# Will this change to a Trainium2 kernel pass its check?

The kernel runs 3 model parts in a row (sana, mpt1b, qwenmoe) on the 8 cores of one Trainium2 chip. It is written with Tile and Bass and kept as a source tree under src/, which a build step joins into one file. The check builds it, runs it in the instruction-level simulator with the race detector on, and compares the outputs with a reference. The source before the change passes.

## The change

~~~diff
--- a/src/common/consts.py
+++ b/src/common/consts.py
@@ -15,18 +15,19 @@
     "eps": ("keep", 832, (P, 4), F32),
     "vecs": ("keep", 864, (ROWS, P), BF),
     "smask": ("keep", 1120, (P, 132), BF),
+    "delta": ("keep", 17504, (P, 16, 16), BF),
+    "pick": ("keep", 18016, (P, 16), BF),
+    "tables": ("work", 27808, (P, 532), F32),
 }
 EPS = (1e-5, 1e-6, -0.5)
 def tables(k):
-    heads = np.arange(P) // 32
-    same = heads[:, None] == heads[None, :]
-    mask = np.concatenate([same, heads[:, None] == np.arange(4)[None, :]], axis=1)
-    k.table["eye"] = k.nc.inline_tensor(np.eye(P, dtype=np.float32), name="eye")
-    k.table["smask"] = k.nc.inline_tensor(mask.astype(np.float32), name="smask")
+    heads, one = np.arange(P) // 32, np.eye(16)
+    same = np.concatenate([heads[:, None] == heads[None, :], heads[:, None] == np.arange(4)[None, :]], axis=1)
+    columns = [np.eye(P), same, np.tile(one.reshape(1, -1), (P, 1)), np.tile(one, (8, 1))]
+    k.table["tables"] = k.nc.inline_tensor(np.concatenate(columns, axis=1).astype(np.float32), name="tables")
 def load(k):
     nc, b = k.nc, k.buf
-    nc.gpsimd.dma_start(out=b["ident"][:], in_=k.table["eye"][:, :]).then_inc(k.sem("ident"), 16)
-    nc.gpsimd.dma_start(out=b["smask"][:], in_=k.table["smask"][:, :]).then_inc(k.sem("smask"), 16)
+    nc.scalar.dma_start(out=b["tables"][:], in_=k.table["tables"][:, :]).then_inc(k.sem("tables"), 16)
     nc.vector.memset(b["vecs"][:], 0.0).then_inc(k.sem("const"), 1)
     nc.vector.memset(b["ones"][:], 1.0).then_inc(k.sem("const"), 1)
     for i, e in enumerate(EPS):
@@ -40,9 +41,17 @@
             parts.append((b["vecs"][row + whole : row + whole + 1, 0 : length % P], source[whole * P : length].unsqueeze(0)))
         for out, in_ in parts:
             nc.scalar.dma_start(out=out, in_=in_).then_inc(k.sem("vecs"), 16)
+def cast_tables(k):
+    nc, b = k.nc, k.buf
+    nc.vector.wait_ge(k.sem("tables"), 16)
+    at = 0
+    for name, width in (("ident", P), ("smask", 132), ("delta", 256), ("pick", 16)):
+        out = b[name][:].rearrange("p a c -> p (a c)") if name == "delta" else b[name][:]
+        nc.vector.tensor_copy(out, b["tables"][:, at : at + width]).then_inc(k.sem("cast"), 1)
+        at += width
 def turn_vectors(k):
     nc, b = k.nc, k.buf
-    nc.tensor.wait_ge(k.sem("ident"), 16)
+    nc.tensor.wait_ge(k.sem("cast"), 1)
     nc.tensor.wait_ge(k.sem("vecs"), 16 * VECTOR_PARTS)
     bank = k.bank[SIDE][:].bitcast(BF)
     flip(nc, bank, [b["vecs"][:, :]], b["ident"]).then_inc(k.full[SIDE], 1)
--- a/src/common/pe.py
+++ b/src/common/pe.py
@@ -1,3 +1,4 @@
+from src.common.arena import SIDE
 def chain(nc, out, pairs, first=True, close=True):
     for i, (lhsT, rhs) in enumerate(pairs):
         last = nc.tensor.matmul(out, lhsT, rhs, start=first and i == 0, stop=close and i == len(pairs) - 1)
@@ -7,4 +8,8 @@
         rows, w = block.shape[0], block.shape[1]
         last = nc.tensor.transpose(bank[0:w, j * pitch : j * pitch + rows], block, ident[0:rows, 0:rows])
     return last
+def warm(k, n, uses):
+    k.nc.tensor.wait_ge(k.free[SIDE], uses)
+    for _ in range(n):
+        k.nc.tensor.matmul(k.bank[SIDE][:, 0:128], k.buf["ident"][:], k.buf["ident"][:], start=True, stop=True)
 
--- a/src/common/section.py
+++ b/src/common/section.py
@@ -6,12 +6,14 @@
             self.used = (*self.used, name)
         return super().__getitem__(name)
 @contextmanager
-def section(k, name):
+def section(k, name, apart=()):
     end = k.sem("done." + name)
     k.buf.used = ()
     done = {(end, 1): []}
     with k.tc.tile_critical(name=name, done=done):
         yield
         k.nc.gpsimd.nop().then_inc(end, 1)
-        done[(end, 1)] += [k.buf[n][:] for n in k.buf.used]
+        done[(end, 1)] += [k.buf[n][:] for n in k.buf.used if n not in apart]
+        for n in apart:
+            done[(k.sem("done." + n), 1)] = [k.buf[n][:]]
 
--- a/src/mpt1b/ln_in.py
+++ b/src/mpt1b/ln_in.py
@@ -6,10 +6,9 @@
 OTHER = ((range(0, 5), True), (range(5, 10), True), (range(10, 16), False))
 NORM = ln_rows.RowNorm("mln", 512, 0, LN_IN, (FIRST, OTHER, OTHER), DIM, G_A, None)
 def _rows(k, i):
-    return k.buf["y0"][:, i + 1].rearrange("p r c -> p (r c)")[:, 0:DIM]
+    return k.buf[f"y0_{i + 1}"][:].rearrange("p r c -> p (r c)")[:, 0:DIM]
 def keep_residual(k, i):
-    rows = k.buf["y0"][:, i + 1].rearrange("p r c -> p (r c)")
-    k.nc.sync.wait_ge(arrival(k, "y0", i + 1), 16)
+    rows = k.buf[f"y0_{i + 1}"][:].rearrange("p r c -> p (r c)")
     k.nc.sync.dma_start(out=k.buf["m.res"][:, i, :], in_=rows[:, bass.ds(k.core * COLS, COLS)]).then_inc(k.sem(f"m.res{i}"), 16)
 def measure(k, i):
     k.nc.vector.wait_ge(arrival(k, "y0", i + 1), 16)
@@ -21,4 +20,8 @@
     ln_rows.normalize(k, NORM, i, _rows(k, i), k.buf["m.z"][:, i % 2, :])
 def turn(k, i):
     ln_rows.turn(k, NORM, i, k.buf["m.z"][:, i % 2, :], k.buf["m.h"][:, i])
+def wait_read(k, engine):
+    engine.wait_ge(k.sem("mln_z"), 3)
+    for i in range(3):
+        engine.wait_ge(k.sem(f"m.res{i}"), 16)
 
--- a/src/qwenmoe/attend.py
+++ b/src/qwenmoe/attend.py
@@ -10,10 +10,9 @@
     nc.tensor.wait_ge(k.free[4 + m % 3], m // 3)
     blocks = [b["q.qb"][:, HEAD * h : HEAD * (h + 1)] for h in range(2)]
     flip(nc, bank, blocks, b["ident"], pitch=TOKENS).then_inc(k.full[4 + m % 3], 1)
-    nc.vector.wait_ge(k.sem("delta"), 16)
     nc.vector.wait_ge(k.full[4 + m % 3], m // 3 + 1)
     queries = bank[:, 0:32].rearrange("p (h b) -> p h b", h=2).unsqueeze(3).to_broadcast([P, 2, TOKENS, TOKENS])
-    own = b["q.delta"][:].unsqueeze(1).to_broadcast([P, 2, TOKENS, TOKENS])
+    own = b["delta"][:].unsqueeze(1).to_broadcast([P, 2, TOKENS, TOKENS])
     nc.vector.tensor_tensor(b["q.qm"][:], queries, own, op=ALU.mult).then_inc(k.free[4 + m % 3], 1)
 def score(k):
     nc, b, v, m = k.nc, k.buf, k.sem("att_v"), F_QUERY
@@ -60,7 +59,7 @@
     flip(nc, bank, blocks, b["ident"], pitch=TOKENS).then_inc(k.full[4 + m % 3], 1)
     nc.vector.wait_ge(k.full[4 + m % 3], m // 3 + 1)
     probs = bank[:, 0:64].rearrange("p (g b) -> p g b", g=4).unsqueeze(3).to_broadcast([P, 4, TOKENS, TOKENS])
-    own = b["q.delta"][:].unsqueeze(1).to_broadcast([P, 4, TOKENS, TOKENS])
+    own = b["delta"][:].unsqueeze(1).to_broadcast([P, 4, TOKENS, TOKENS])
     nc.vector.tensor_tensor(b["q.pm"][:], probs, own, op=ALU.mult).then_inc(k.free[4 + m % 3], 1)
 def mix(k):
     nc, b, m, n = k.nc, k.buf, F_PROBS, MIX
--- a/src/qwenmoe/keys.py
+++ b/src/qwenmoe/keys.py
@@ -1,16 +1,7 @@
-import numpy as np
 from src.common.kit import BF, P
 from src.common.pe import flip
 from src.common.stream import filled
-from src.qwenmoe.config import KEYS, TOKENS
-def table(k):
-    one = np.eye(TOKENS, dtype=np.float32)
-    k.table["delta"] = k.nc.inline_tensor(one.reshape(1, -1), name="delta")
-    k.table["pick"] = k.nc.inline_tensor(np.tile(one, (8, 1)), name="pick")
-def load(k):
-    source = k.table["delta"][:, :].to_broadcast([P, TOKENS * TOKENS])
-    k.nc.gpsimd.dma_start(out=k.buf["q.delta"][:].rearrange("p b m -> p (b m)"), in_=source).then_inc(k.sem("delta"), 16)
-    k.nc.gpsimd.dma_start(out=k.buf["q.pick"][:], in_=k.table["pick"][:, :]).then_inc(k.sem("pick"), 16)
+from src.qwenmoe.config import KEYS
 def turn(k, g):
     nc = k.nc
     m, slot = KEYS[g], f"q.K{g // 4}"
--- a/src/qwenmoe/plan.py
+++ b/src/qwenmoe/plan.py
@@ -1,7 +1,7 @@
 from src.common.kit import BF, F32, P
 from src.common.stream import TAIL, narrow
 from src.mpt1b import config as mpt
-from src.qwenmoe.config import CHUNKS, COLS, EXTRA, PAST, QK, ROWS, TOKENS
+from src.qwenmoe.config import CHUNKS, COLS, EXTRA, PAST, QK, ROWS, TOKENS, V
 from src.sana import config as sana
 CORE = ("core_a", "core_b", "hbm")
 SHARDS = {
@@ -10,8 +10,6 @@
     "qwenmoe_k_past": (None, CORE, None, None), "qwenmoe_v_past": (None, CORE, None, None),
 }
 EARLY_BUFFERS = {
-    "q.delta": ("keep", 17504, (P, TOKENS, TOKENS), BF),
-    "q.pick": ("keep", 18016, (P, TOKENS), BF),
     "q.xr": ("ring", TAIL, (TOKENS, 8, COLS), BF),
     "q.xs": ("ring", TAIL + 4096, (ROWS, COLS), BF),
 }
@@ -60,9 +58,9 @@
 def loads(k):
     i, square = k.ins, (CHUNKS, COLS)
     keys = _cache_loads(k, "k", (narrow(0), narrow(1)), (sana.KV + 6, sana.KV + 7))
-    places = {"q": (narrow(10), mpt.V[2]), "k": (narrow(11), mpt.OUT[2]), "v": (("work", 0), mpt.ATTEND[2] + 1)}
+    places = {"q": (("c", 0), None), "k": (("c", 8192), None), "v": (narrow(10), mpt.V[2])}
     first = [(f"q.w{n}", at, square, _chunks(i[f"qwenmoe_w_{n}"][:, :]), after) for n, (at, after) in places.items()]
-    values = _cache_loads(k, "v", (("c", 0), ("c", 8192)), (None, None))
-    last = [("q.wo", narrow(10), square, _chunks(i["qwenmoe_w_o"][:, :]), QK)]
+    values = _cache_loads(k, "v", (("c", 0), ("c", 8192)), (QK, QK))
+    last = [("q.wo", narrow(10), square, _chunks(i["qwenmoe_w_o"][:, :]), V)]
     return keys, first, values + last
 
--- a/src/qwenmoe/rows.py
+++ b/src/qwenmoe/rows.py
@@ -12,7 +12,6 @@
     gather_tokens(k, k.buf["q.parts"][:], k.buf["m.part"][1:ROWS:2, 0, :], arrival(k, "qpart", 0))
 def add_up(k):
     nc, b = k.nc, k.buf
-    nc.tensor.wait_ge(k.sem("pick"), 16)
     nc.tensor.wait_ge(arrival(k, "qx", 0), 16)
     nc.tensor.wait_ge(arrival(k, "qpart", 0), 16)
     residual = b["q.xr"][:].rearrange("t r c -> t (r c)")
@@ -20,7 +19,7 @@
         n, cols = SUM + c, slice(512 * c, 512 * (c + 1))
         acc = k.bank[n % 4][0:TOKENS, :]
         nc.tensor.wait_ge(k.free[n % 4], n // 4)
-        nc.tensor.matmul(acc, b["q.pick"][:], b["q.parts"][:, cols], start=True, stop=False)
+        nc.tensor.matmul(acc, b["pick"][:], b["q.parts"][:, cols], start=True, stop=False)
         nc.tensor.matmul(acc, b["ident"][0:TOKENS, 0:TOKENS], residual[:, cols], start=False, stop=True).then_inc(k.full[n % 4], 1)
         engine, copy = (nc.scalar, nc.scalar.copy) if c % 2 else (nc.vector, nc.vector.tensor_copy)
         engine.wait_ge(k.full[n % 4], n // 4 + 1)
--- a/src/sana/down.py
+++ b/src/sana/down.py
@@ -11,5 +11,9 @@
     nc.vector.wait_ge(k.full[n % 4], n // 4 + 1)
     nc.vector.tensor_tensor(b["ys"][:, t, :], acc, b["x1"][:, t, :], op=ALU.add).then_inc(k.free[n % 4], 1)
     nc.gpsimd.wait_ge(k.free[n % 4], n // 4 + 1)
-    gather_rows(k, b["y0"][:, t], b["ys"][:, t, :], arrival(k, "y0", t))
+    gather_rows(k, b[f"y0_{t}"][:], b["ys"][:, t, :], arrival(k, "y0", t))
+def gathered(k):
+    for t in DOWN_ORDER:
+        k.nc.sync.wait_ge(arrival(k, "y0", t), 16)
+        k.nc.sync.nop().then_inc(k.sem(f"done.y0_{t}"), 1)
 
--- a/src/sana/ln_in.py
+++ b/src/sana/ln_in.py
@@ -6,8 +6,8 @@
 OTHER = ((range(0, 5), True), (range(5, 10), True), (range(10, 18), False))
 NORM = ln_rows.RowNorm("ln", 448, 0, LN_IN, (FIRST, OTHER, OTHER, OTHER), DIM, G_A, B_A)
 def load(k, t):
-    rows = k.ins["sana_x"][t * P : (t + 1) * P, :]
-    k.nc.sync.dma_start(out=k.buf["x"][:, t, :], in_=rows).then_inc(k.sem(f"x{t}"), 16)
+    queue, rows = k.nc.sync if t >= 2 else k.nc.scalar, k.ins["sana_x"][t * P : (t + 1) * P, :]
+    queue.dma_start(out=k.buf["x"][:, t, :], in_=rows).then_inc(k.sem(f"x{t}"), 16)
 def measure(k, t):
     k.nc.vector.wait_ge(k.sem(f"x{t}"), 16)
     ln_rows.measure(k, NORM, t, k.buf["x"][:, t, :])
--- a/src/sana/mix.py
+++ b/src/sana/mix.py
@@ -1,5 +1,6 @@
 from src.common.arena import SIDE
-from src.common.kit import ALU, BF, P
+from src.common.exchange import arrival
+from src.common.kit import ALU, P
 from src.common.outbox import post, turn_out
 from src.sana.config import F_MIX, F_QUERY, GROUPS, MIX, STATE
 def attend(k, t):
@@ -36,4 +37,7 @@
     nc.scalar.copy(b["mixR"][:, t, :], bank[0:32, 256:384]).then_inc(k.free[4 + m % 3], 1)
     nc.gpsimd.wait_ge(k.free[4 + m % 3], m // 3 + 1)
     post(k, b["mixT"], b["mixO"], b["mixR"], "mix", t)
+def wait_gathered(k, engine):
+    for t in range(4):
+        engine.wait_ge(arrival(k, "mix", t), 32)
 
--- a/src/sana/plan.py
+++ b/src/sana/plan.py
@@ -13,7 +13,7 @@
     "mixT": ("b", 0, (P, TILES, CHUNKS, P), BF),
     "h2T": ("a", 0, (P, TILES, CHUNKS, P), BF),
     "hidT": ("b", 0, (P, TILES, CHUNKS, P), BF),
-    "y0": ("c", 0, (P, TILES, 8, COLS), BF),
+    **{f"y0_{t}": ("c", 4480 * t, (P, 8, COLS), BF) for t in range(TILES)},
     "brow": ("keep", 1408, (1, BROW), BF),
     "xres": ("keep", 4832, (P, TILES, COLS), BF),
     "x1": ("keep", 7072, (P, TILES, COLS), F32),
--- a/src/sana/state.py
+++ b/src/sana/state.py
@@ -15,7 +15,7 @@
                 rhs = b["vt"][:, t, cols] if right is None else right
                 last = nc.tensor.matmul(out, b["kt"][:, t, cols], rhs, start=t == 0, stop=t == TILES - 1)
     last.then_inc(k.full[SIDE], 1)
-    nc.vector.wait_ge(k.sem("smask"), 16)
+    nc.vector.wait_ge(k.sem("cast"), 4)
     nc.vector.wait_ge(k.full[SIDE], STATE + 1)
     for g, w in GROUPS:
         state, ksum = bank[0:w, 129 * g : 129 * g + w], bank[0:w, 129 * g + 128 : 129 * g + 129]
--- a/src/sana/up.py
+++ b/src/sana/up.py
@@ -26,4 +26,7 @@
     nc.vector.tensor_copy(b["hidR"][0:24, t, :], bank[0:24, 256:384]).then_inc(k.free[4 + m % 3], 1)
     nc.gpsimd.wait_ge(k.free[4 + m % 3], m // 3 + 1)
     post(k, b["hidT"], b["hidO"], b["hidR"], "hid", t)
+def wait_input(k, engine):
+    for t in range(4):
+        engine.wait_ge(arrival(k, "h2", t), 32)
 
--- a/src/schedule.py
+++ b/src/schedule.py
@@ -1,5 +1,5 @@
 from contextlib import ExitStack
-from src.common import acts, consts, exchange, stream
+from src.common import acts, consts, exchange, pe, stream
 from src.common.arena import open_arena, place
 from src.common.kit import Kit, P
 from src.common.section import section
@@ -27,27 +27,35 @@
         open_arena(stack, k)
         consts.tables(k)
         alibi.table(k)
-        keys.table(k)
         for buffers in (consts.BUFFERS, plan.BUFFERS, m_plan.BUFFERS, m_plan.MLP_BUFFERS, q_plan.EARLY_BUFFERS, q_plan.BUFFERS):
             place(k, buffers)
         first = plan.loads(k)
         m_first, m_ups, m_downs = m_plan.loads(k)
         q_keys, q_first, q_last = q_plan.loads(k)
         stream.place_loads(k, [*first, *m_first, *q_keys, *m_ups, *m_downs, *q_first, *q_last])
-        with section(k, "rows"):
+        tiles = [f"y0_{t}" for t in range(4)]
+        with section(k, "sana", apart=tiles):
             sana_loads(k, [*first, *m_first])
             sana_attention(k)
+            mix.wait_gathered(k, k.nc.sync)
+            stream.issue(k, q_keys[0:1])
             sana_mlp(k)
+            up.wait_input(k, k.nc.sync)
+            stream.issue(k, q_keys[1:2])
+            down.gathered(k)
+        for t in (1, 2, 3, 0):
+            store_rows(k, 0, t, k.buf[tiles[t]])
+        with section(k, "mpt"):
             for i in range(3):
                 m_ln_in.keep_residual(k, i)
-            stream.issue(k, [*q_keys, *m_ups, *m_downs[0:2]])
+            stream.issue(k, [*m_ups, *m_downs[0:2]])
+            m_ln_in.wait_read(k, k.nc.sync)
+            stream.issue(k, q_first[0:2])
             mpt_attention(k)
             m_up.wait_input(k, k.nc.sync)
-            stream.issue(k, [*m_downs[2:4], *q_first])
+            stream.issue(k, [*m_downs[2:4], *q_first[2:3]])
         with section(k, "mlp"):
             mpt_mlp(k)
-        for t in range(4):
-            store_rows(k, 0, t, k.buf["y0"][:, t])
         with section(k, "tokens"):
             qwen_scores(k, q_last)
         store_rows(k, 1, 0, k.buf["m.y1_0"])
@@ -62,27 +70,29 @@
     ln_in.load(k, 1)
     k.core = k.nc.sync.partition_id()
     k.head0 = plan.first_column(k.nc.sync, k.core)
-    stream.issue(k, loads[0:2])
+    stream.issue(k, loads[0:1])
     project.load_head_rows(k)
-    ln_in.load(k, 2)
-    ln_in.load(k, 3)
+    stream.issue(k, loads[1:2])
+    consts.load(k)
+    for t in (2, 3):
+        ln_in.load(k, t)
     stream.issue(k, loads[2:3])
     out.load(k)
     stream.issue(k, loads[3:])
-    consts.load(k)
     project.load_column_rows(k)
     alibi.load(k)
-    keys.load(k)
 def sana_attention(k):
     acts.use(k, acts.LOG_EXP)
     state.clear(k)
     ln_mid.clear(k)
     up.clear(k)
     ln_in.measure(k, 0)
+    consts.cast_tables(k)
     ln_in.normalize(k, 0)
     ln_in.measure(k, 1)
     consts.turn_vectors(k)
     ln_in.turn(k, 0)
+    pe.warm(k, 28, 1)
     for t in range(4):
         project.keys(k, t)
         if t < 3:
@@ -145,11 +155,12 @@
     m_ln_in.turn(k, 0)
     for i in range(3):
         qkv.keys(k, i)
+        if i < 2:
+            m_ln_in.measure(k, i + 1)
+            m_ln_in.normalize(k, i + 1)
         if i:
             attend.score(k, i - 1)
         if i < 2:
-            m_ln_in.measure(k, i + 1)
-            m_ln_in.normalize(k, i + 1)
             m_ln_in.turn(k, i + 1)
         else:
             attend.mix(k, 0)
@@ -177,8 +188,6 @@
         keys.turn(k, g)
     for m in keys.KEYS[5:]:
         k.nc.gpsimd.wait_ge(k.free[4 + m % 3], m // 3 + 1)
-    for t in range(4):
-        k.nc.gpsimd.wait_ge(exchange.arrival(k, "y0", t), 16)
 def mpt_mlp(k):
     acts.use(k, acts.GELU)
     q_project.load(k)
~~~

## Review

The diff moves the loads, the y0 tiles and the sections of src/schedule.py, so that file comes first. Which order do the sections and loads have before the change, and what stands around consts.load?

~~~text
$ cat -n src/schedule.py | sed -n '1,80p'
1	from contextlib import ExitStack
2	from src.common import acts, consts, exchange, stream
3	from src.common.arena import open_arena, place
4	from src.common.kit import Kit, P
5	from src.common.section import section
6	from src.mpt1b import alibi, attend, qkv
7	from src.mpt1b import config as mpt
8	from src.mpt1b import down as m_down
9	from src.mpt1b import ln_in as m_ln_in
10	from src.mpt1b import ln_mid as m_ln_mid
11	from src.mpt1b import out as m_out
12	from src.mpt1b import plan as m_plan
13	from src.mpt1b import up as m_up
14	from src.qwenmoe import attend as q_attend
15	from src.qwenmoe import keys
16	from src.qwenmoe import out as q_out
17	from src.qwenmoe import plan as q_plan
18	from src.qwenmoe import project as q_project
19	from src.qwenmoe import rows as q_rows
20	from src.sana import down, ln_in, ln_mid, mix, out, plan, project, state, up
21	SENDS = (1 + 4 * 8) + (3 * 5 + 1) + 4
22	def store_rows(k, out, t, name):
23	    k.nc.sync.dma_start(out=k.outs[out][t * P : (t + 1) * P, :], in_=name.rearrange("p r c -> p (r c)"))
24	def run(tc, ins, outs):
25	    with ExitStack() as stack:
26	        k = Kit(tc, ins, outs)
27	        open_arena(stack, k)
28	        consts.tables(k)
29	        alibi.table(k)
30	        keys.table(k)
31	        for buffers in (consts.BUFFERS, plan.BUFFERS, m_plan.BUFFERS, m_plan.MLP_BUFFERS, q_plan.EARLY_BUFFERS, q_plan.BUFFERS):
32	            place(k, buffers)
33	        first = plan.loads(k)
34	        m_first, m_ups, m_downs = m_plan.loads(k)
35	        q_keys, q_first, q_last = q_plan.loads(k)
36	        stream.place_loads(k, [*first, *m_first, *q_keys, *m_ups, *m_downs, *q_first, *q_last])
37	        with section(k, "rows"):
38	            sana_loads(k, [*first, *m_first])
39	            sana_attention(k)
40	            sana_mlp(k)
41	            for i in range(3):
42	                m_ln_in.keep_residual(k, i)
43	            stream.issue(k, [*q_keys, *m_ups, *m_downs[0:2]])
44	            mpt_attention(k)
45	            m_up.wait_input(k, k.nc.sync)
46	            stream.issue(k, [*m_downs[2:4], *q_first])
47	        with section(k, "mlp"):
48	            mpt_mlp(k)
49	        for t in range(4):
50	            store_rows(k, 0, t, k.buf["y0"][:, t])
51	        with section(k, "tokens"):
52	            qwen_scores(k, q_last)
53	        store_rows(k, 1, 0, k.buf["m.y1_0"])
54	        with section(k, "decode"):
55	            qwen_mix(k)
56	        for i in (1, 2):
57	            store_rows(k, 1, i, k.buf[f"m.y1_{i}"])
58	        k.nc.sync.dma_start(out=outs[2][:, :], in_=k.buf["q.y2"][:].rearrange("t r c -> t (r c)"))
59	def sana_loads(k, loads):
60	    exchange.open_doors(k)
61	    ln_in.load(k, 0)
62	    ln_in.load(k, 1)
63	    k.core = k.nc.sync.partition_id()
64	    k.head0 = plan.first_column(k.nc.sync, k.core)
65	    stream.issue(k, loads[0:2])
66	    project.load_head_rows(k)
67	    ln_in.load(k, 2)
68	    ln_in.load(k, 3)
69	    stream.issue(k, loads[2:3])
70	    out.load(k)
71	    stream.issue(k, loads[3:])
72	    consts.load(k)
73	    project.load_column_rows(k)
74	    alibi.load(k)
75	    keys.load(k)
76	def sana_attention(k):
77	    acts.use(k, acts.LOG_EXP)
78	    state.clear(k)
79	    ln_mid.clear(k)
80	    up.clear(k)
~~~

Those lines show consts.load at line 72 of sana_loads, ahead of project.load_column_rows, alibi.load and keys.load, and y0 stored after section mlp. The diff places y0_0..3 at c, tables at work 27808. Which mpt tiles does each region hold, at which byte offsets?

~~~text
$ grep -rnE '\("(keep|work|ring|a|b|c)", |TAIL\b.*=|SIDE\b.*=|^def narrow|^def region|bytes' src
src/mpt1b/plan.py:11:    "m.h": ("a", 0, (P, TILES, CHUNKS, P), BF),
src/mpt1b/plan.py:12:    "m.mixT": ("b", 4608, (P, TILES, CHUNKS, P), BF),
src/mpt1b/plan.py:13:    "m.h2T": ("a", 0, (P, TILES, CHUNKS, P), BF),
src/mpt1b/plan.py:14:    "m.res": ("keep", 4832, (P, TILES, COLS), BF),
src/mpt1b/plan.py:15:    "m.x1": ("keep", 7072, (P, TILES, COLS), F32),
src/mpt1b/plan.py:16:    "m.alibi": ("keep", 13120, (P, 2, 384), F32),
src/mpt1b/plan.py:17:    "m.slope": ("keep", 16192, (P, 2), BF),
src/mpt1b/plan.py:18:    "m.neg": ("keep", 17472, (P, 2), F32),
src/mpt1b/plan.py:19:    "mmidst": ("keep", 16224, (P, TILES, 1, 6), F32),
src/mpt1b/plan.py:20:    "mmidgot": ("keep", 16320, (P, TILES, 8, 6), F32),
src/mpt1b/plan.py:21:    "mlnst": ("keep", 16896, (P, TILES, 4, 6), F32),
src/mpt1b/plan.py:22:    "mlnmv": ("keep", 17184, (P, TILES, 2), F32),
src/mpt1b/plan.py:23:    "mlntmp": ("keep", 17216, (P, TILES), F32),
src/mpt1b/plan.py:24:    "mlnr": ("keep", 17248, (P, TILES), F32),
src/mpt1b/plan.py:25:    "mmidmv": ("keep", 17280, (P, TILES, 2), F32),
src/mpt1b/plan.py:26:    "mmidtmp": ("keep", 17312, (P, TILES), F32),
src/mpt1b/plan.py:27:    "mmidr": ("keep", 17344, (P, TILES), F32),
src/mpt1b/plan.py:28:    "m.max": ("keep", 17376, (P, 6), F32),
src/mpt1b/plan.py:29:    "m.sum": ("keep", 17408, (P, 6), F32),
src/mpt1b/plan.py:30:    "m.inv": ("keep", 17440, (P, 6), F32),
src/mpt1b/plan.py:31:    "m.qkT": ("work", 0, (P, 4, TILES * P), BF),
src/mpt1b/plan.py:32:    "m.v": ("work", 3072, (P, TILES, COLS), BF),
src/mpt1b/plan.py:33:    "m.s": ("work", 4608, (P, 2, 384), F32),
src/mpt1b/plan.py:34:    "m.p": ("work", 7680, (P, 2, 384), BF),
src/mpt1b/plan.py:35:    "m.pT": ("work", 9216, (P, 2, 384), BF),
src/mpt1b/plan.py:36:    "m.mixO": ("work", 10976, (P, TILES, COLS), BF),
src/mpt1b/plan.py:37:    "m.zs": ("work", 14048, (P, 2, COLS), BF),
src/mpt1b/plan.py:38:    "m.h2O": ("work", 15200, (P, TILES, COLS), BF),
src/mpt1b/plan.py:39:    "m.z": ("work", 24736, (P, 2, DIM), BF),
src/mpt1b/plan.py:40:    "m.gap": ("work", 24736, (P, 2, 384), F32),
src/mpt1b/plan.py:41:    "m.qk": ("work", 32928, (P, 2, 512), BF),
src/mpt1b/plan.py:44:    "m.part": ("b", 0, (P, TILES, DIM), BF),
src/mpt1b/plan.py:45:    "m.got": ("work", 24736, (P, 2, 8, COLS), BF),
src/mpt1b/plan.py:46:    "m.y1_0": ("a", 0, (P, 8, COLS), BF),
src/mpt1b/plan.py:47:    "m.y1_1": ("a", 4096, (P, 8, COLS), BF),
src/mpt1b/plan.py:48:    "m.ys": ("work", 12512, (P, TILES, COLS), BF),
src/mpt1b/plan.py:49:    "m.hid": ("work", 32928, (P, 2, 512), BF),
src/mpt1b/plan.py:50:    "m.hidT": ("work", 16736, (P, TILES, 8, P), BF),
src/mpt1b/plan.py:51:    "m.y1_2": ("a", 8192, (P, 8, COLS), BF),
src/qwenmoe/plan.py:13:    "q.delta": ("keep", 17504, (P, TOKENS, TOKENS), BF),
(123 lines in all)
~~~

The schedule lines left open how regions are built and how a tile claims its bytes. How large is each region in src/common/arena.py, the module that src/schedule.py imports open_arena and place from, and what does place do?

~~~text
$ cat -n src/common/arena.py | sed -n '1,60p'
1	from concourse import mybir
2	from src.common.kit import F32, P
3	BASE = 16_512
4	REGIONS = {"ring": 103_680, "a": 18_432, "b": 18_432, "c": 17_920, "keep": 18_432, "work": 35_904}
5	ACC, FLIP, SIDE = (0, 1, 2, 3), (4, 5, 6), 7
6	def start_of(region):
7	    names = list(REGIONS)
8	    return BASE + sum(REGIONS[n] for n in names[: names.index(region)])
9	def open_arena(stack, k):
10	    nc = k.nc
11	    assert nc.sbuf_base <= BASE, nc.sbuf_base
12	    slab = nc.sbuf_tensor("arena", [P, BASE + sum(REGIONS.values()) - nc.sbuf_base], mybir.dt.uint8)
13	    stack.enter_context(slab)
14	    for b in range(8):
15	        k.buf[f"bank{b}"] = stack.enter_context(nc.psum_tensor(f"bank{b}", [P, 512], F32))
16	    k.full = [k.sem(f"full{b}") for b in range(8)]
17	    k.free = [k.sem(f"free{b}") for b in range(8)]
18	def place(k, buffers):
19	    for name, (region, offset, shape, dtype) in buffers.items():
20	        size = dtype_size(dtype)
21	        for n in shape[1:]:
22	            size *= n
23	        assert offset % 32 == 0 and offset + size <= REGIONS[region], (name, offset, size)
24	        k.buf[name] = k.nc.alloc_sbuf_tensor_at(name, list(shape), dtype, offset=start_of(region) + offset)
25	def dtype_size(dtype):
26	    return 4 if dtype == F32 else 2
~~~

Region work starts 'tables' at 27808 and holds 532 F32 values, 2128 bytes, to 29936; the grep output was cut before sana. Hazards so far: tables sharing with sana work tiles, c bytes of y0 reused by q.wq and q.wk, one queue holding both x and tables. Which sana tiles in work cross 27808 to 29936?

~~~text
$ cat -n src/sana/plan.py | sed -n '1,80p'
1	import concourse.bass as bass
2	from src.common.kit import BF, F32, P
3	from src.common.stream import wide
4	from src.sana.config import BROW, CHUNKS, COLS, DIM, HEAD_COLS, REPEATED, TILES
5	CORE = ("core_a", "core_b", "hbm")
6	SHARDS = {
7	    "sana_w_o": (None, CORE), "sana_b_o": (CORE,), "sana_g_m": (CORE,), "sana_b_m": (CORE,),
8	    "sana_w_mup": (None, CORE), "sana_b_mup": (CORE,), "sana_w_mdown": (None, CORE), "sana_b_mdown": (CORE,),
9	}
10	BUFFERS = {
11	    "x": ("c", 0, (P, TILES, DIM), BF),
12	    "h": ("a", 0, (P, TILES, CHUNKS, P), BF),
13	    "mixT": ("b", 0, (P, TILES, CHUNKS, P), BF),
14	    "h2T": ("a", 0, (P, TILES, CHUNKS, P), BF),
15	    "hidT": ("b", 0, (P, TILES, CHUNKS, P), BF),
16	    "y0": ("c", 0, (P, TILES, 8, COLS), BF),
17	    "brow": ("keep", 1408, (1, BROW), BF),
18	    "xres": ("keep", 4832, (P, TILES, COLS), BF),
19	    "x1": ("keep", 7072, (P, TILES, COLS), F32),
20	    "lnst": ("keep", 11552, (P, TILES, 5, 6), F32),
21	    "lnmv": ("keep", 12032, (P, TILES, 2), F32),
22	    "lntmp": ("keep", 12064, (P, TILES), F32),
23	    "lnr": ("keep", 12096, (P, TILES), F32),
24	    "midst": ("keep", 12128, (P, TILES, 1, 6), F32),
25	    "midgot": ("keep", 12224, (P, TILES, 8, 6), F32),
26	    "midmv": ("keep", 12992, (P, TILES, 2), F32),
27	    "midtmp": ("keep", 13024, (P, TILES), F32),
28	    "midr": ("keep", 13056, (P, TILES), F32),
29	    "kt": ("work", 0, (P, TILES, HEAD_COLS), BF),
30	    "vt": ("work", 2304, (P, TILES, HEAD_COLS), BF),
31	    "qs": ("work", 4608, (P, 2, HEAD_COLS), BF),
32	    "qT": ("work", 5760, (P, 3, TILES * P), BF),
33	    "saug": ("work", 8832, (P, 3, 132), BF),
34	    "den": ("work", 9632, (P, 2, 3, 4), F32),
35	    "rec": ("work", 9728, (P, 2, 3, 4), F32),
36	    "ms": ("work", 9824, (P, 2, HEAD_COLS), BF),
37	    "mixO": ("work", 10976, (P, TILES, 256), BF),
38	    "mixR": ("work", 13024, (32, TILES, P), BF),
39	    "zs": ("work", 14048, (P, 2, HEAD_COLS), BF),
40	    "h2O": ("work", 15200, (P, TILES, 256), BF),
41	    "h2R": ("work", 17248, (32, TILES, P), BF),
42	    "hs": ("work", 18272, (P, 2, HEAD_COLS), BF),
43	    "hidO": ("work", 19424, (P, TILES, 256), BF),
44	    "hidR": ("work", 21472, (32, TILES, P), BF),
45	    "ys": ("work", 22496, (P, TILES, COLS), BF),
46	}
47	def first_column(engine, core):
48	    first = core * HEAD_COLS - ((core + 1) >> 3) * REPEATED
49	    return engine.snap(first.with_bounds(min_val=0, max_val=DIM - HEAD_COLS))
50	def _heads(k, source):
51	    def parts(slot):
52	        cols = bass.ds(k.head0, HEAD_COLS)
53	        rows = source[0:2176, cols].rearrange("(k p) c -> p k c", p=P)
54	        return [(slot[:, 0:17, :], rows), (slot[0:64, 17, :], source[2176:DIM, cols])]
55	    return parts
56	def _by_core(source, rows):
57	    per = source[0 : rows * (DIM // rows)].rearrange("(r f) c -> r f c", f=rows)
58	    n = DIM // rows
59	    def parts(slot):
60	        out = [(slot[:, g : 2 * n : 2, :], per[:, P * g : P * (g + 1), :].rearrange("r p c -> p r c")) for g in range(2)]
61	        for r in range(7):
62	            rest = source[rows * r + 256 : rows * r + 288, :].rearrange("(h p) c -> p h c", h=2)
63	            out.append((slot[16 * r : 16 * r + 16, 16:18, :], rest))
64	        if rows == COLS:
65	            out.append((slot[112:128, 16, :], source[2216:2232, :]))
66	            out.append((slot[112:120, 17, :], source[2232:2240, :]))
67	        else:
68	            first = 7 * rows - REPEATED
69	            out.append((slot[REPEATED:P, 14, :], source[first + REPEATED : first + P, :]))
70	            out.append((slot[:, 15, :], source[first + P : first + 256, :]))
71	            out.append((slot[112:128, 16:18, :], source[first + 256 : first + 288, :].rearrange("(h p) c -> p h c", h=2)))
72	        return out
73	    return parts
74	def loads(k):
75	    i = k.ins
76	    heads, cols = (CHUNKS, HEAD_COLS), (CHUNKS, COLS)
77	    return [
78	        ("sana.wk", wide(0), heads, _heads(k, i["sana_w_k"]), None),
79	        ("sana.wv", wide(1), heads, _heads(k, i["sana_w_v"]), None),
80	        ("sana.wq", wide(2), heads, _heads(k, i["sana_w_q"]), None),
~~~

The arena lines gave the region sizes; place asserts alignment and bounds and allocates each buffer at its offset, with no check for overlap. The diff adds cast_tables beside the vecs loads. In src/common/consts.py, on which engines do the table loads, memsets and vector loads stand, and does anything else increment the sem cast or tables?

~~~text
$ cat -n src/common/consts.py | sed -n '1,60p'
1	import numpy as np
2	from src.common.arena import SIDE
3	from src.common.kit import BF, F32, P
4	from src.common.pe import flip
5	VECTORS = (
6	    ("sana_g_a", 0, 2240), ("sana_b_a", 18, 2240), ("sana_g_m", 36, 280), ("sana_b_m", 39, 280),
7	    ("mpt1b_g_a", 42, 2048), ("mpt1b_g_m", 58, 256), ("qwenmoe_g_a", 60, 2048),
8	)
9	ROWS = 76
10	VECTOR_PARTS = 11
11	BUFFERS = {
12	    "ident": ("keep", 0, (P, P), BF),
13	    "ones": ("keep", 256, (P, P), BF),
14	    "cols": ("keep", 512, (P, 80), F32),
15	    "eps": ("keep", 832, (P, 4), F32),
16	    "vecs": ("keep", 864, (ROWS, P), BF),
17	    "smask": ("keep", 1120, (P, 132), BF),
18	}
19	EPS = (1e-5, 1e-6, -0.5)
20	def tables(k):
21	    heads = np.arange(P) // 32
22	    same = heads[:, None] == heads[None, :]
23	    mask = np.concatenate([same, heads[:, None] == np.arange(4)[None, :]], axis=1)
24	    k.table["eye"] = k.nc.inline_tensor(np.eye(P, dtype=np.float32), name="eye")
25	    k.table["smask"] = k.nc.inline_tensor(mask.astype(np.float32), name="smask")
26	def load(k):
27	    nc, b = k.nc, k.buf
28	    nc.gpsimd.dma_start(out=b["ident"][:], in_=k.table["eye"][:, :]).then_inc(k.sem("ident"), 16)
29	    nc.gpsimd.dma_start(out=b["smask"][:], in_=k.table["smask"][:, :]).then_inc(k.sem("smask"), 16)
30	    nc.vector.memset(b["vecs"][:], 0.0).then_inc(k.sem("const"), 1)
31	    nc.vector.memset(b["ones"][:], 1.0).then_inc(k.sem("const"), 1)
32	    for i, e in enumerate(EPS):
33	        last = nc.vector.memset(b["eps"][:, i : i + 1], e)
34	    last.then_inc(k.sem("const"), 1)
35	    nc.scalar.wait_ge(k.sem("const"), 1)
36	    for name, row, length in VECTORS:
37	        whole, source = length // P, k.ins[name]
38	        parts = [(b["vecs"][row : row + whole, :], source[0 : whole * P].rearrange("(k p) -> k p", p=P))]
39	        if length % P:
40	            parts.append((b["vecs"][row + whole : row + whole + 1, 0 : length % P], source[whole * P : length].unsqueeze(0)))
41	        for out, in_ in parts:
42	            nc.scalar.dma_start(out=out, in_=in_).then_inc(k.sem("vecs"), 16)
43	def turn_vectors(k):
44	    nc, b = k.nc, k.buf
45	    nc.tensor.wait_ge(k.sem("ident"), 16)
46	    nc.tensor.wait_ge(k.sem("vecs"), 16 * VECTOR_PARTS)
47	    bank = k.bank[SIDE][:].bitcast(BF)
48	    flip(nc, bank, [b["vecs"][:, :]], b["ident"]).then_inc(k.full[SIDE], 1)
49	    nc.vector.wait_ge(k.full[SIDE], 1)
50	    nc.vector.tensor_copy(b["cols"][:, 0:ROWS], bank[:, 0:ROWS]).then_inc(k.free[SIDE], 1)
~~~

The first schedule lines stopped inside sana_attention. What order do the engines see in sana_attention, sana_mlp and mpt_attention, and where would pe.warm and the moved measure stand?

~~~text
$ cat -n src/schedule.py | sed -n '76,155p'
76	def sana_attention(k):
77	    acts.use(k, acts.LOG_EXP)
78	    state.clear(k)
79	    ln_mid.clear(k)
80	    up.clear(k)
81	    ln_in.measure(k, 0)
82	    ln_in.normalize(k, 0)
83	    ln_in.measure(k, 1)
84	    consts.turn_vectors(k)
85	    ln_in.turn(k, 0)
86	    for t in range(4):
87	        project.keys(k, t)
88	        if t < 3:
89	            ln_in.normalize(k, t + 1)
90	            ln_in.turn(k, t + 1)
91	        if t < 2:
92	            ln_in.measure(k, t + 2)
93	        project.values(k, t)
94	    k.nc.gpsimd.wait_ge(k.sem("door"), 16)
95	    project.query(k, 0)
96	    state.gather(k)
97	    project.query(k, 1)
98	    project.turn_query(k, 0)
99	    mix.attend(k, 0)
100	    project.query(k, 2)
101	    mix.turn(k, 0)
102	    project.turn_query(k, 1)
103	    mix.attend(k, 1)
104	    project.query(k, 3)
105	    mix.turn(k, 1)
106	    project.turn_query(k, 2)
107	    mix.attend(k, 2)
108	    project.turn_query(k, 3)
109	    mix.turn(k, 2)
110	    mix.attend(k, 3)
111	    mix.turn(k, 3)
112	    alibi.make(k)
113	def sana_mlp(k):
114	    acts.use(k, acts.GELU)
115	    out.step(k, 0)
116	    out.step(k, 1)
117	    ln_mid.root(k, 0)
118	    out.step(k, 2)
119	    ln_mid.normalize(k, 0)
120	    ln_mid.turn(k, 0)
121	    ln_mid.root(k, 1)
122	    out.step(k, 3)
123	    ln_mid.normalize(k, 1)
124	    ln_mid.turn(k, 1)
125	    ln_mid.root(k, 2)
126	    up.step(k, 0)
127	    ln_mid.normalize(k, 2)
128	    ln_mid.turn(k, 2)
129	    ln_mid.root(k, 3)
130	    up.step(k, 1)
131	    up.turn(k, 0)
132	    ln_mid.normalize(k, 3)
133	    ln_mid.turn(k, 3)
134	    up.step(k, 2)
135	    up.turn(k, 1)
136	    up.step(k, 3)
137	    up.turn(k, 2)
138	    up.turn(k, 3)
139	    acts.use(k, acts.LOG_EXP)
140	    for i in range(4):
141	        down.step(k, i)
142	def mpt_attention(k):
143	    m_ln_in.measure(k, 0)
144	    m_ln_in.normalize(k, 0)
145	    m_ln_in.turn(k, 0)
146	    for i in range(3):
147	        qkv.keys(k, i)
148	        if i:
149	            attend.score(k, i - 1)
150	        if i < 2:
151	            m_ln_in.measure(k, i + 1)
152	            m_ln_in.normalize(k, i + 1)
153	            m_ln_in.turn(k, i + 1)
154	        else:
155	            attend.mix(k, 0)
~~~

Work tiles of src/sana/plan.py end with ys, 22496 plus 2240, at 24736; the sana row tile that normalize writes is not among them, so overlap with tables is open. cast and tables were not used in src/common/consts.py. Where are the uses of SIDE and y0?

~~~text
$ grep -rnE 'SIDE\]|"work", (2[4-9]|3)|buf\["(x|y0|z|y0_)|"cast"|"tables"|b\["z"|def (wide|narrow)|TAIL =|"(ident|smask|delta|pick)"|f"x\{|"z"|q\.(delta|pick)' src
src/mpt1b/down.py:34:    total = k.bank[SIDE][:, 0:COLS]
src/mpt1b/down.py:36:    nc.tensor.wait_ge(k.free[SIDE], REDUCE + i)
src/mpt1b/down.py:37:    chain(nc, total, [(b["ident"][:, :], b["m.got"][:, i % 2, r, :]) for r in range(8)]).then_inc(k.full[SIDE], 1)
src/mpt1b/down.py:38:    nc.vector.wait_ge(k.full[SIDE], REDUCE + i + 1)
src/mpt1b/down.py:39:    nc.vector.tensor_tensor(b["m.ys"][:, i, :], total, b["m.x1"][:, i, :], op=ALU.add).then_inc(k.free[SIDE], 1)
src/mpt1b/down.py:40:    nc.gpsimd.wait_ge(k.free[SIDE], REDUCE + i + 1)
src/mpt1b/plan.py:32:    "m.v": ("work", 3072, (P, TILES, COLS), BF),
src/mpt1b/plan.py:39:    "m.z": ("work", 24736, (P, 2, DIM), BF),
src/mpt1b/plan.py:40:    "m.gap": ("work", 24736, (P, 2, 384), F32),
src/mpt1b/plan.py:41:    "m.qk": ("work", 32928, (P, 2, 512), BF),
src/mpt1b/plan.py:45:    "m.got": ("work", 24736, (P, 2, 8, COLS), BF),
src/mpt1b/plan.py:49:    "m.hid": ("work", 32928, (P, 2, 512), BF),
src/mpt1b/ln_in.py:9:    return k.buf["y0"][:, i + 1].rearrange("p r c -> p (r c)")[:, 0:DIM]
src/mpt1b/ln_in.py:11:    rows = k.buf["y0"][:, i + 1].rearrange("p r c -> p (r c)")
src/mpt1b/up.py:29:    flip(nc, bank, [b["m.hid"][:, g, P * j : P * (j + 1)] for j in range(4)], b["ident"]).then_inc(k.full[4 + m % 3], 1)
src/mpt1b/attend.py:9:    nc.tensor.wait_ge(k.free[SIDE], TURN + i + 1)
src/mpt1b/attend.py:44:        flip(nc, bank, [b["m.p"][:, h, P * r : P * (r + 1)] for r in range(i + 1)], b["ident"]).then_inc(k.full[4 + m % 3], 1)
src/mpt1b/qkv.py:16:        nc.scalar.wait_ge(k.full[SIDE], TURN + i - 1)
src/mpt1b/qkv.py:34:    nc.tensor.wait_ge(k.free[SIDE], TURN + i)
src/mpt1b/qkv.py:35:    bank = k.bank[SIDE][:].bitcast(BF)
src/mpt1b/qkv.py:36:    flip(nc, bank, [b["m.qk"][:, i % 2, P * g : P * (g + 1)] for g in range(4)], b["ident"]).then_inc(k.full[SIDE], 1)
src/mpt1b/qkv.py:37:    nc.vector.wait_ge(k.full[SIDE], TURN + i + 1)
src/mpt1b/qkv.py:39:    nc.vector.tensor_copy(out, bank[:, 0:512].rearrange("p (g f) -> p g f", g=4)).then_inc(k.free[SIDE], 1)
src/qwenmoe/project.py:16:    k.nc.sync.wait_ge(k.free[SIDE], REDUCE + 1)
src/qwenmoe/rows.py:15:    nc.tensor.wait_ge(k.sem("pick"), 16)
src/qwenmoe/rows.py:23:        nc.tensor.matmul(acc, b["q.pick"][:], b["q.parts"][:, cols], start=True, stop=False)
src/qwenmoe/rows.py:24:        nc.tensor.matmul(acc, b["ident"][0:TOKENS, 0:TOKENS], residual[:, cols], start=False, stop=True).then_inc(k.full[n % 4], 1)
src/qwenmoe/rows.py:44:    flip(nc, bank, blocks, b["ident"], pitch=TOKENS).then_inc(k.full[4 + m % 3], 1)
src/qwenmoe/plan.py:13:    "q.delta": ("keep", 17504, (P, TOKENS, TOKENS), BF),
src/qwenmoe/plan.py:14:    "q.pick": ("keep", 18016, (P, TOKENS), BF),
src/qwenmoe/plan.py:47:    "q.mixO": ("work", 2560, (P, 32), BF),
src/qwenmoe/plan.py:48:    "q.ys": ("work", 3136, (TOKENS, COLS), BF),
src/qwenmoe/plan.py:49:    "q.y2": ("work", 3648, (TOKENS, 8, COLS), BF),
src/qwenmoe/attend.py:12:    flip(nc, bank, blocks, b["ident"], pitch=TOKENS).then_inc(k.full[4 + m % 3], 1)
src/qwenmoe/attend.py:13:    nc.vector.wait_ge(k.sem("delta"), 16)
src/qwenmoe/attend.py:16:    own = b["q.delta"][:].unsqueeze(1).to_broadcast([P, 2, TOKENS, TOKENS])
src/qwenmoe/attend.py:60:    flip(nc, bank, blocks, b["ident"], pitch=TOKENS).then_inc(k.full[4 + m % 3], 1)
src/qwenmoe/attend.py:63:    own = b["q.delta"][:].unsqueeze(1).to_broadcast([P, 4, TOKENS, TOKENS])
src/qwenmoe/attend.py:90:    flip(nc, bank, [b["q.mx"][:, HEAD * h : HEAD * (h + 1)] for h in range(2)], b["ident"], pitch=TOKENS).then_inc(k.full[4 + m % 3], 1)
src/qwenmoe/keys.py:8:    k.table["delta"] = k.nc.inline_tensor(one.reshape(1, -1), name="delta")
(80 lines in all)
~~~

The schedule order is now printed up to line 155, inside mpt_attention, yet not who waits before a slot is overwritten by an issued load, and the diff moves q_keys, q.wq, q.wk and q.wv. How does src/common/stream.py, imported by the plans, place slots and guard each load?

~~~text
$ cat -n src/common/stream.py | sed -n '1,70p'
1	from src.common.arena import start_of
2	from src.common.kit import BF, P
3	WIDE, NARROW = 10_368, 8_192
4	TAIL = 12 * NARROW
5	def wide(j):
6	    return ("ring", WIDE * j)
7	def narrow(j):
8	    return ("ring", NARROW * j)
9	def place_loads(k, loads):
10	    for name, (region, offset), shape, _, _ in loads:
11	        k.buf[name] = k.nc.alloc_sbuf_tensor_at(name, [P, *shape], BF, offset=start_of(region) + offset)
12	def filled(k, name):
13	    return k.sem(f"filled.{name}")
14	def issue(k, loads):
15	    sp = k.nc.sync
16	    for name, _, _, parts, after in loads:
17	        if after is not None:
18	            sp.wait_ge(k.full[after % 4], after // 4 + 1)
19	        for slot_part, source in parts(k.buf[name]):
20	            sp.dma_start(out=slot_part, in_=source).then_inc(filled(k, name), 16)
~~~

An issued load in src/common/stream.py whose after is not None waits for full[after % 4] at after // 4 + 1; with None stream.py adds no wait of its own. Open: q_keys at narrow(0), narrow(1) issued during sana, q.wv at narrow(10), c reused after QK. Which loads share those slots, and what do the step constants equal? The row tile of src/sana/ln_in.py stayed unprinted.

~~~text
$ grep -rnE '(wide|narrow)\([0-9a-z]|^([A-Z_]+, )*(KV|V|QK|OUT|ATTEND|UP|DOWN|DOWN_ORDER|STATE|SUM|MIX|REDUCE|TURN|F_[A-Z]+|KEYS)\b.*=|"c", [0-9]|_z"|\[NORM|_loads\(|"xn"|xhat|"ring", ' src
src/mpt1b/config.py:8:QK, V, SCORE, ATTEND, OUT = (28, 30, 34), (29, 33, 39), (31, 35, 42), (37, 40, 45), (44, 47, 48)
src/mpt1b/config.py:9:UP = ((49, 50), (55, 62), (68, 71))
src/mpt1b/config.py:10:DOWN = ((51, 52, 53, 54), (63, 66, 67, 70), (72, 73, 75, 76))
src/mpt1b/config.py:11:LN_IN, PROBS, F_MID, F_UP = 28, 37, (43, 48, 49), ((54, 55), (56, 59), (62, 63))
src/mpt1b/config.py:12:TURN, REDUCE, SIDE_END = 2, 5, 8
src/mpt1b/plan.py:57:    first = [(f"m.w{n}", narrow(8 + j), square, _chunks(i[f"mpt1b_w_{n}"][:, :]), None) for j, n in enumerate("qkvo")]
src/mpt1b/plan.py:59:    up = [(f"m.up{j}", narrow(2 + j), (4, MID), _chunks(w[512 * j : 512 * (j + 1), :]), free[j]) for j in range(4)]
src/mpt1b/plan.py:62:    down = [(f"m.down{j}", narrow(6 + j), (2, DIM), _chunks(w[COLS * j : COLS * (j + 1), :]), free[j]) for j in range(4)]
src/qwenmoe/config.py:9:SUM, QK, V, SCORE, MIX, OUT, ACC_END = 56, 60, 61, 64, 69, 74, 77
src/qwenmoe/config.py:10:KEYS = (44, 45, 46, 47, 50, 51, 52, 53)
src/qwenmoe/config.py:11:RMS, F_QUERY, F_PROBS, F_MIX, FLIP_END = 57, 58, 60, 61, 64
src/qwenmoe/plan.py:15:    "q.xr": ("ring", TAIL, (TOKENS, 8, COLS), BF),
src/qwenmoe/plan.py:16:    "q.xs": ("ring", TAIL + 4096, (ROWS, COLS), BF),
src/qwenmoe/plan.py:21:    "q.sq": ("ring", TAIL, (TOKENS, 2048), BF),
src/qwenmoe/plan.py:22:    "q.h": ("ring", TAIL + 4608, (P, CHUNKS, TOKENS), BF),
src/qwenmoe/plan.py:56:def _cache_loads(k, which, places, after):
src/qwenmoe/plan.py:62:    keys = _cache_loads(k, "k", (narrow(0), narrow(1)), (sana.KV + 6, sana.KV + 7))
src/qwenmoe/plan.py:63:    places = {"q": (narrow(10), mpt.V[2]), "k": (narrow(11), mpt.OUT[2]), "v": (("work", 0), mpt.ATTEND[2] + 1)}
src/qwenmoe/plan.py:65:    values = _cache_loads(k, "v", (("c", 0), ("c", 8192)), (None, None))
src/qwenmoe/plan.py:66:    last = [("q.wo", narrow(10), square, _chunks(i["qwenmoe_w_o"][:, :]), QK)]
src/sana/config.py:9:DOWN_ORDER = (1, 2, 3, 0)
src/sana/config.py:10:KV, QUERY, MIX, OUT, UP, DOWN, ACC_END = 0, 8, 12, 16, 20, 24, 28
src/sana/config.py:11:LN_IN, F_QUERY, F_MIX, F_MID, F_UP, FLIP_END = 0, (12, 14, 16, 17), (13, 15, 18, 19), (20, 21, 22, 24), (23, 25, 26, 27), 28
src/sana/config.py:12:STATE, SIDE_END = 1, 2
src/sana/plan.py:11:    "x": ("c", 0, (P, TILES, DIM), BF),
src/sana/plan.py:16:    "y0": ("c", 0, (P, TILES, 8, COLS), BF),
src/sana/plan.py:78:        ("sana.wk", wide(0), heads, _heads(k, i["sana_w_k"]), None),
src/sana/plan.py:79:        ("sana.wv", wide(1), heads, _heads(k, i["sana_w_v"]), None),
src/sana/plan.py:80:        ("sana.wq", wide(2), heads, _heads(k, i["sana_w_q"]), None),
src/sana/plan.py:81:        ("sana.wo", wide(3), cols, _by_core(i["sana_w_o"], HEAD_COLS), None),
src/sana/plan.py:82:        ("sana.wup", wide(4), cols, _by_core(i["sana_w_mup"], COLS), None),
src/sana/plan.py:83:        ("sana.wdown", wide(5), cols, _by_core(i["sana_w_mdown"], COLS), None),
src/schedule.py:36:        stream.place_loads(k, [*first, *m_first, *q_keys, *m_ups, *m_downs, *q_first, *q_last])
src/schedule.py:38:            sana_loads(k, [*first, *m_first])
src/schedule.py:59:def sana_loads(k, loads):
src/common/ln_rows.py:29:    nc.vector.tensor_scalar(out, rows, mean, root, ALU.subtract, ALU.mult).then_inc(k.sem(s.tag + "_z"), 1)
src/common/ln_rows.py:32:    nc.tensor.wait_ge(k.sem(s.tag + "_z"), i + 1)
src/common/stream.py:5:def wide(j):
src/common/stream.py:6:    return ("ring", WIDE * j)
src/common/stream.py:7:def narrow(j):
(44 lines in all)
~~~

The diff makes sync wait for mln_z at 3 before q.wq and q.wk overwrite the y0 bytes in c, and ln_rows was named in src/mpt1b/ln_in.py of the diff. Which lines in src/common/ln_rows.py increment that count, on which engines, and what do normalize and measure read?

~~~text
$ grep -rnE '^.+$' src/common/ln_rows.py
1:from dataclasses import dataclass
2:from src.common.kit import ACT, ALU, BF, P
3:from src.common.norm import inverse_root, stats
4:from src.common.pe import flip
5:@dataclass(frozen=True)
6:class RowNorm:
7:    tag: str
8:    piece: int
9:    eps: int
10:    first: int
11:    groups: tuple
12:    width: int
13:    gain: int
14:    bias: int | None
15:def measure(k, s, i, rows):
16:    nc, b = k.nc, k.buf
17:    v, a = k.sem(s.tag + "_v"), k.sem(s.tag + "_a")
18:    mv = b[s.tag + "mv"]
19:    stats(nc, b[s.tag + "st"][:, i], rows, s.piece).then_inc(v, 1)
20:    nc.vector.wait_ge(v, 2 * i + 1)
21:    nc.vector.bn_aggr(mv[:, i, :], b[s.tag + "st"][:, i].rearrange("p c s -> p (c s)")).then_inc(v, 1)
22:    nc.scalar.wait_ge(v, 2 * i + 2)
23:    out, scratch = b[s.tag + "r"][:, i : i + 1], b[s.tag + "tmp"][:, i : i + 1]
24:    inverse_root(nc, out, scratch, mv[:, i, 1:2], b["eps"][:, s.eps : s.eps + 1], a, 2 * i)
25:def normalize(k, s, i, rows, out):
26:    nc, b = k.nc, k.buf
27:    nc.vector.wait_ge(k.sem(s.tag + "_a"), 2 * i + 2)
28:    mean, root = b[s.tag + "mv"][:, i, 0:1], b[s.tag + "r"][:, i : i + 1]
29:    nc.vector.tensor_scalar(out, rows, mean, root, ALU.subtract, ALU.mult).then_inc(k.sem(s.tag + "_z"), 1)
30:def turn(k, s, i, rows, h):
31:    nc, b = k.nc, k.buf
32:    nc.tensor.wait_ge(k.sem(s.tag + "_z"), i + 1)
33:    for g, (chunks, by_act) in enumerate(s.groups[i]):
34:        m = s.first + 3 * i + g
35:        bank = k.bank[4 + m % 3][:].bitcast(BF)
36:        if m >= 3:
37:            nc.tensor.wait_ge(k.free[4 + m % 3], m // 3)
38:        blocks = [rows[:, P * c : min(P * (c + 1), s.width)] for c in chunks]
39:        flip(nc, bank, blocks, b["ident"]).then_inc(k.full[4 + m % 3], 1)
40:        engine = nc.scalar if by_act else nc.vector
(57 lines in all)
~~~

ln_rows line 29 adds 1 to mln_z per tile on vector, after its read of the rows, so 3 covers three tiles. Slots and steps printed: QK is 60, V is 61, mpt.V[2] is 39. Who reads q.wq, q.wk, q.wv at which step, and at which count do engines wait for a mix or h2 arrival?

~~~text
$ grep -rnE 'def (arrival|post|gather_[a-z]+)|sem\(f?"(arr|got|in)|arrival\(k, (tag|name|f?"(mix|h2))|q\.w|q\.V|\b(QK|V)\b.*[+-]|qwen.*\bV\b|, arrived|issue\(k, q_last|issue\(k, loads\)|project\.(load|query|key|value|step|qk|v)' src
src/qwenmoe/project.py:6:from src.qwenmoe.config import ANGLE_PARTS, BIAS_PARTS, CHUNKS, COLS, QK, RMS, ROWS, TOKENS, V
src/qwenmoe/project.py:24:            nc.tensor.wait_ge(filled(k, "q.w" + name), 16)
src/qwenmoe/project.py:25:            pairs = [(b["q.h"][:, c, :], b["q.w" + name][:, c, :]) for c in range(CHUNKS)]
src/qwenmoe/project.py:30:    for n, out, first in ((QK, b["q.qk"][:].rearrange("t g s e -> t (g s e)"), 0), (V, b["q.v"][:], 2 * COLS)):
src/qwenmoe/project.py:39:    nc.vector.wait_ge(k.free[QK % 4], QK // 4 + 1)
src/qwenmoe/plan.py:63:    places = {"q": (narrow(10), mpt.V[2]), "k": (narrow(11), mpt.OUT[2]), "v": (("work", 0), mpt.ATTEND[2] + 1)}
src/qwenmoe/plan.py:64:    first = [(f"q.w{n}", at, square, _chunks(i[f"qwenmoe_w_{n}"][:, :]), after) for n, (at, after) in places.items()]
src/qwenmoe/plan.py:66:    last = [("q.wo", narrow(10), square, _chunks(i["qwenmoe_w_o"][:, :]), QK)]
src/qwenmoe/attend.py:5:from src.qwenmoe.config import COLS, F_MIX, F_PROBS, F_QUERY, HEAD, KEYS, MIX, PAST, SCALE, SCORE, TOKENS, V
src/qwenmoe/attend.py:69:        nc.tensor.wait_ge(filled(k, f"q.V{j}"), 16)
src/qwenmoe/attend.py:73:            (b["q.pm"][:, 2 * h + s, t, :], b[f"q.V{t // 8}"][:, 2 * (t % 8) + h, P * s : P * (s + 1)])
src/qwenmoe/attend.py:79:    nc.vector.wait_ge(k.free[V % 4], V // 4 + 1)
src/qwenmoe/out.py:8:    nc.tensor.wait_ge(filled(k, "q.wo"), 16)
src/qwenmoe/out.py:13:    chain(nc, acc, [(mixed[:, c, :], b["q.wo"][:, c, :]) for c in range(CHUNKS)]).then_inc(k.full[n % 4], 1)
src/sana/up.py:12:    nc.tensor.wait_ge(arrival(k, "h2", t), 32)
src/sana/out.py:14:    nc.tensor.wait_ge(arrival(k, "mix", t), 32)
src/schedule.py:66:    project.load_head_rows(k)
src/schedule.py:73:    project.load_column_rows(k)
src/schedule.py:87:        project.keys(k, t)
src/schedule.py:93:        project.values(k, t)
src/schedule.py:95:    project.query(k, 0)
src/schedule.py:97:    project.query(k, 1)
src/schedule.py:100:    project.query(k, 2)
src/schedule.py:104:    project.query(k, 3)
src/schedule.py:184:    q_project.load(k)
src/schedule.py:201:    stream.issue(k, loads)
src/common/stream.py:14:def issue(k, loads):
src/common/exchange.py:4:def arrival(k, what, t):
src/common/exchange.py:5:    return k.sem(f"got.{what}{t}")
src/common/exchange.py:10:def gather_rows(k, dst, src, sem):
src/common/exchange.py:12:def gather_rest(k, dst, src, sem):
src/common/exchange.py:14:def gather_tokens(k, dst, src, sem):
src/common/outbox.py:11:def post(k, into, main, rest, what, t):
~~~

Section mpt now loads q.wq and q.wk into c bytes 0 to 16384, over y0 tiles whose store_rows transfers Tile orders. Which docs lines say how Tile orders a critical section against accesses ahead of it?

~~~text
$ grep -rnE 'tile_critical|done=|overlap' docs
(library or docs, not printed)
~~~

The src grep showed src/sana/out.py line 14 and src/sana/up.py line 12 waiting for the same count 32 on mix and h2 arrivals, and QK, V in src/qwenmoe/project.py. The docs grep pointed to 02-tile.md line 154, on tensors that alloc_sbuf_tensor_at put on the same bytes. Does the changed kernel pass the check?

## Verdict

1. The change loads one constant table, casts it on vector, adds warm matmuls, splits y0 and section rows, and moves the Qwen loads.
2. Table: work 27808 to 29936. ys ends at 24736, m.gap at 27808; m.z is written later by vector, behind its own wait for cast 4 in state. Tensor waits for cast 1 (ident); state waits for cast 4. No increment order is ambiguous.
3. Bank 7: warm waits for free[7] at 1, given after the cols copy (consts.py line 50). Later SIDE matmuls stand on the same engine, and state restarts its sums at t == 0.
4. q_keys overwrite wk and wv at ring 0 to 16384. Guards are steps 6 and 7: full[2] and full[3] at 2. The last key and value steps are likely these.
5. Sync waits for mix and h2 at 32, the count src/sana/out.py and up.py already use.
6. q.wq and q.wk cover c bytes 0 to 16384, over y0 tiles. mln_z grows by one per tile after vector reads it, so 3 is exact; the m.res waits cover the copies. The stores are ordered by Tile. This weighs most and likely holds.
7. q.wv takes narrow(10) after mpt.V[2]. Values wait for QK and q.wo for V; q.wo already made sync wait for QK in that issue.
8. Open: the whole body of project.py, state.clear and the moved score order were not read. No failure was found.

Forecast: passes.

## The check

~~~text
tile_stack_sana_mpt1b_qwenmoe.py: 42 modules, 1612 lines
Relative error of output 0 in the simulator: 2.831e-03
Relative error of output 1 in the simulator: 4.248e-03
Relative error of output 2 in the simulator: 5.190e-03
1 passed
~~~

## What the pass rests on

The run passed with three outputs near 0.003 to 0.005 relative error. The safety of the y0 bytes in c seems to rest on m_ln_in.wait_read in src/schedule.py. Which guards stand in the free list of the m_ups and m_downs loads ahead of it on sync, and do they already cover the reads of y0?

~~~text
$ cat -n src/mpt1b/plan.py | sed -n '50,75p'
50	    "m.hidT": ("work", 16736, (P, TILES, 8, P), BF),
51	    "m.y1_2": ("a", 8192, (P, 8, COLS), BF),
52	}
53	def _chunks(source):
54	    return lambda slot: [(slot[:, :, :], source.rearrange("(c p) n -> p c n", p=P))]
55	def loads(k):
56	    i, square, w = k.ins, (CHUNKS, COLS), k.ins["mpt1b_w_up"]
57	    first = [(f"m.w{n}", narrow(8 + j), square, _chunks(i[f"mpt1b_w_{n}"][:, :]), None) for j, n in enumerate("qkvo")]
58	    free = (sana.QUERY + 3, sana.OUT + 3, sana.OUT + 3, sana.UP + 3)
59	    up = [(f"m.up{j}", narrow(2 + j), (4, MID), _chunks(w[512 * j : 512 * (j + 1), :]), free[j]) for j in range(4)]
60	    w = i["mpt1b_w_down"]
61	    free = (sana.DOWN + 3, sana.DOWN + 3, QK[2], QK[2])
62	    down = [(f"m.down{j}", narrow(6 + j), (2, DIM), _chunks(w[COLS * j : COLS * (j + 1), :]), free[j]) for j in range(4)]
63	    return first, up, down
~~~

The c bytes of y0 are read by measure and normalize in src/schedule.py. Which lines of the changed file stand between the wait_read call and the issue of q.wq and q.wk?

~~~text
$ cat -n src/schedule.py | sed -n '34,66p'
34	        q_keys, q_first, q_last = q_plan.loads(k)
35	        stream.place_loads(k, [*first, *m_first, *q_keys, *m_ups, *m_downs, *q_first, *q_last])
36	        tiles = [f"y0_{t}" for t in range(4)]
37	        with section(k, "sana", apart=tiles):
38	            sana_loads(k, [*first, *m_first])
39	            sana_attention(k)
40	            mix.wait_gathered(k, k.nc.sync)
41	            stream.issue(k, q_keys[0:1])
42	            sana_mlp(k)
43	            up.wait_input(k, k.nc.sync)
44	            stream.issue(k, q_keys[1:2])
45	            down.gathered(k)
46	        for t in (1, 2, 3, 0):
47	            store_rows(k, 0, t, k.buf[tiles[t]])
48	        with section(k, "mpt"):
49	            for i in range(3):
50	                m_ln_in.keep_residual(k, i)
51	            stream.issue(k, [*m_ups, *m_downs[0:2]])
52	            m_ln_in.wait_read(k, k.nc.sync)
53	            stream.issue(k, q_first[0:2])
54	            mpt_attention(k)
55	            m_up.wait_input(k, k.nc.sync)
56	            stream.issue(k, [*m_downs[2:4], *q_first[2:3]])
57	        with section(k, "mlp"):
58	            mpt_mlp(k)
59	        with section(k, "tokens"):
60	            qwen_scores(k, q_last)
61	        store_rows(k, 1, 0, k.buf["m.y1_0"])
62	        with section(k, "decode"):
63	            qwen_mix(k)
64	        for i in (1, 2):
65	            store_rows(k, 1, i, k.buf[f"m.y1_{i}"])
66	        k.nc.sync.dma_start(out=outs[2][:, :], in_=k.buf["q.y2"][:].rearrange("t r c -> t (r c)"))
~~~

The m_ups and m_downs[0:2] guards name sana steps, so they do not cover mpt reads of y0; wait_read is the line between those reads and the loads of q.wq and q.wk. If sync loses the mln_z wait and keeps the m.res waits, does the check still pass?

In wait_read, the wait of sync for mln_z at 3 keeps the loads of q.wq (c 0 to 8192) and q.wk (c 8192 to 16384) behind the reads of y0_1, y0_2 and y0_3 by measure and normalize on vector. The guards of m_ups and m_downs[0:2] name sana steps, and the m.res waits cover the copies, not the vector reads. Without it nothing read orders those loads after the vector reads of the same bytes, so a data race should be reported.

~~~diff
--- a/src/mpt1b/ln_in.py
+++ b/src/mpt1b/ln_in.py
@@ -21,7 +21,6 @@
 def turn(k, i):
     ln_rows.turn(k, NORM, i, k.buf["m.z"][:, i % 2, :], k.buf["m.h"][:, i])
 def wait_read(k, engine):
-    engine.wait_ge(k.sem("mln_z"), 3)
     for i in range(3):
         engine.wait_ge(k.sem(f"m.res{i}"), 16)
 
~~~

The build should accept the kernel and the run likely fails with RaceCondition between a load of q.wq or q.wk on sync and a vector read of a y0 tile. A bad read reported on a y0 tile is the less likely outcome.

~~~text
tile_stack_sana_mpt1b_qwenmoe.py: 42 modules, 1611 lines
E   concourse.bass_interp.WorkerRaceCondition: Worker process crashed during simulation: 1 (exit code 1), 2 (exit code 1), 3 (exit code 1), 5 (exit code 1), 6 (exit code 1), 8 (exit code 1)
E   Worker 1 raised bass_rust.RaceCondition: Single-core race (core 0)
E   WRITE(timed_kernel/q.wq_234) without proper synchronization with prior op READ(timed_kernel/y0_1_109) which is DVE instruction #147, but this WRITE is only synchronized with DVE instructions through #146. The current op is SDMA packets on HWDGE queue of SP (qSPDynamicHW) engines 0,1,2,3,4,5,6,7,8,9,10,11,12,13,14,15 (#65 on engine 0).
E   Prior Instruction I-1536 : DVE BNStats wait:S[done.sana]>=1 out=[dt.float32@timed_kernel/mlnst_151_set:[[72, 128], [1, 6]]] in=[dt.bfloat16@timed_kernel/y0_1_109_set:[[2240, 128], [1, 512]]]  layer=timed_kernel
E   Current Instruction I-1533 :  SP DMACopy wait:S[DMAHW0_88]>=16 out=[dt.bfloat16@timed_kernel/q.wq_234_set:[[4096, 128], [256, 16], [1, 256]]] in=[dt.bfloat16@qwenmoe_w_q_set:[[1024, 32], [32768, 16], [1, 1024]]] queue=qSPDynamicHW mode=Copy oob_is_err=True cce_op=AluOpType.bypass single_packet=False dst_dge_shape=(262144, 4, 512, 16, 1048576, 32, 0, 1) ant_dge_precooked=False  update:S[filled.q.wq]+=16 layer=timed_kernel
E   Prior READ AP: PhysicalAccessPattern(ap=[[2240, 128], [1, 512]], offset=0, dtype=dt.bfloat16, dynamic_ap_info=None, memref='timed_kernel/y0_1_109', memsetref='timed_kernel/y0_1_109_set', shape_register=None, bass_ap=None)
E   Current WRITE AP: PhysicalAccessPattern(ap=[[16384, 32], [256, 16], [4096, 4], [1, 256]], offset=0, dtype=dt.bfloat16, dynamic_ap_info=None, memref='timed_kernel/q.wq_234', memsetref='timed_kernel/q.wq_234_set', shape_register=None, bass_ap=None)
E   Shadow view of prior READ:987
E   Shadow view of current WRITE:1186
E   Prior Instruction Traceback:
E     File "test_sim_stack_sana_mpt1b_qwenmoe.py", line 1161, in test_tile_stack_sana_mpt1b_qwenmoe
E       _rtest()
E     File "test_sim_stack_sana_mpt1b_qwenmoe.py", line 867, in test_tile_stack_sana_mpt1b_qwenmoe
E       _ret = tile_stack_sana_mpt1b_qwenmoe_kernel(tc, ins, outs)
E     File "src/main.py:8, in tile_stack_sana_mpt1b_qwenmoe_kernel
E       schedule__run(tc, ins, outs)
E     File "src/schedule.py:54, in schedule__run
E       schedule__mpt_attention(k)
E     File "src/schedule.py:153, in schedule__mpt_attention
E       mpt1b_ln_in__measure(k, 0)
E     File "src/mpt1b/ln_in.py:15, in mpt1b_ln_in__measure
E       common_ln_rows__measure(k, mpt1b_ln_in__NORM, i, mpt1b_ln_in___rows(k, i))
E     File "src/common/ln_rows.py:19, in common_ln_rows__measure
E       common_norm__stats(nc, b[s.tag + "st"][:, i], rows, s.piece).then_inc(v, 1)
E     File "src/common/norm.py:4, in common_norm__stats
E       last = nc.vector.bn_stats(out[:, c, :], rows[:, c * width : (c + 1) * width])
E   Current Instruction Traceback:
E     File "test_sim_stack_sana_mpt1b_qwenmoe.py", line 1161, in test_tile_stack_sana_mpt1b_qwenmoe
E       _rtest()
E     File "test_sim_stack_sana_mpt1b_qwenmoe.py", line 867, in test_tile_stack_sana_mpt1b_qwenmoe
E       _ret = tile_stack_sana_mpt1b_qwenmoe_kernel(tc, ins, outs)
E     File "src/main.py:8, in tile_stack_sana_mpt1b_qwenmoe_kernel
E       schedule__run(tc, ins, outs)
E     File "src/schedule.py:53, in schedule__run
E       common_stream__issue(k, q_first[0:2])
E     File "src/common/stream.py:20, in common_stream__issue
E       sp.dma_start(out=slot_part, in_=source).then_inc(common_stream__filled(k, name), 16)
E   caused by RuntimeError: in instruction I-1533: OpDebugInfo(OpDebugInfoData { op_name: None, tensorizer_id: None, filename: Some("tile_stack_sana_mpt1b_qwenmoe.py"), lineno: Some(98), bass_funcname: Some("common_stream__issue"), kernel_name: Some("test_tile_stack_sana_mpt1b_qwenmoe:timed_kernel"), 
E   (The other workers' errors are in this exception's `raised`, and on stderr.)
1 failed
~~~

## Why

The changed kernel passes. In src/mpt1b/ln_in.py, wait_read makes sync wait for mln_z at 3 before src/schedule.py issues q.wq and q.wk into region c, on bytes of the y0 tiles. In src/common/ln_rows.py, normalize adds 1 to mln_z per tile, on the vector instruction that reads the rows. With that wait removed and the m.res waits kept, the run failed with RaceCondition: the q.wq write was not synchronized with a bn_stats read of y0_1 in measure(k, 0). The runs do not isolate the cast waits, the warm matmuls, the q_keys guards or the ordering of the stores. To carry away: in these runs, q.wq and q.wk loaded over y0 bytes held with sync waiting for a count that follows the vector reads, and q.wq raced without that wait.

Read before the verdict: src/schedule.py:1-80, src/common/arena.py:1-60, src/sana/plan.py:1-80, src/common/consts.py:1-60, src/schedule.py:76-155, src/common/stream.py:1-70.
